# Will this change to a Trainium2 kernel pass its check?

The kernel runs 3 model parts in a row (wan, longf, mobilellm) on the 8 cores of one Trainium2 chip. It is written with Tile and Bass and kept as a source tree under src/, which a build step joins into one file. The check builds it, runs it in the instruction-level simulator with the race detector on, and compares the outputs with a reference. The source before the change passes.

## The change

~~~diff
--- a/src/common/exchange.py
+++ b/src/common/exchange.py
@@ -29,7 +29,7 @@
 class Net:
     def __init__(self, tc):
         self.tc, self.nc, self.open, self.shared = tc, tc.nc, {}, {}
-        self.lines, self.turn, self.pairs = 0, 0, [[], []]
+        self.lines, self.turn, self.pairs, self.owed = 0, 0, [[], []], []
     def _peer(self, arm, rank, to, n):
         p = get_cc_xor_peer_info(arm.logical, rank ^ to, node_id_4=arm.node_id_4)
         return dict(pid=p.peer_pid, routing_id=p.peer_routing_id, dma_engine_mask=_mask(p.peer_dma_mask, n))
@@ -70,7 +70,10 @@
             engine.clobber_nop([engine.lower_ap(d if _is_ap(d) else d[:]) for d in t.dsts])
             engine.nop().then_inc(here, 1)
         t.dsts = []
+    def owe(self, name):
+        self.owed.append(name)
     def retire(self, engine, *names):
+        names, self.owed = [*self.owed, *names], []
         ts = [self.open.pop(name) for name in names]
         srcs, gone = [s for t in ts for s in t.srcs], self.local(f"gone_{engine.engine.name}")
         with self.tc.tile_critical(done={(gone, 1): srcs}):
--- a/src/common/softmax.py
+++ b/src/common/softmax.py
@@ -15,12 +15,14 @@
     nc = ctx.nc
     nc.vector.reciprocal(st[:, 3:4], st[:, 2:3])
     nc.vector.tensor_scalar(p, p, st[:, 3:4], None, op0=ALU.mult)
-def flip(ctx, ring, p, blocks, out, copy):
+def transposes(ctx, ring, p, blocks):
     nc, m, n = ctx.nc, p.shape[0], blocks[0][1]
     ps = ctx.banks.take(ring, (128, len(blocks), m), BF16)
     for b, (a, _) in enumerate(blocks):
         nc.tensor.transpose(ps[:n, b, :], p[:, a:a + n], ctx.consts.ident[:m, :m])
-    copy(out, ps[:n, :, :])
+    return ps[:n, :, :]
+def flip(ctx, ring, p, blocks, out, copy):
+    copy(out, transposes(ctx, ring, p, blocks))
 def masked_scores(ctx, ps, q, keys, mask):
     nc, m = ctx.nc, ps.shape[0]
     for k, at, n in keys:
--- a/src/wan/attention.py
+++ b/src/wan/attention.py
@@ -1,13 +1,13 @@
 from src.common.matmul import accumulate
 from src.common.order import pipeline
-from src.common.softmax import divide, exponents, flip
+from src.common.softmax import divide, exponents, transposes
 from src.common.types import F32
 from src.common.vectors import wide
 from src.wan.config import HEADS, T
-S, TR, AV = (4, 6), (3,), (2,)
+S, TR, AV = (4, 6), (2, 3), (1,)
 def attend(ctx, keys, values, mix):
     nc, a, vec = ctx.nc, ctx.arena, ctx.vecs["wan"]
-    q, rq, ps, p, pT, st, out = a["qT"], a["rq"], {}, {}, {}, {}, {}
+    q, rq, ps, p, flipped, pT, st, out = a["qT"], a["rq"], {}, {}, {}, {}, {}, {}
     def scores(u):
         t, i = divmod(u, HEADS)
         ps[u] = ctx.banks.take(S, (128, 1024), F32)
@@ -19,8 +19,10 @@
         exponents(ctx, ps[u][:], p[u][:], st[u], rq[:, t:t + 1])
     def turn(u):
         divide(ctx, p[u][:], st[u])
+        flipped[u] = transposes(ctx, TR, p[u][:], [(128 * b, 128) for b in range(8)])
+    def copy(u):
         pT[u] = a.next("pT")
-        flip(ctx, TR, p[u][:], [(128 * b, 128) for b in range(8)], pT[u][:], nc.vector.tensor_copy if u % 3 == 2 else nc.scalar.copy)
+        (nc.vector.tensor_copy if u % 3 == 2 else nc.scalar.copy)(pT[u][:], flipped[u])
     def sums(u):
         t, i = divmod(u, HEADS)
         g, j = divmod(i, 4)
@@ -32,5 +34,5 @@
         if i in (3, 5):
             g, n = i // 4, i % 4 + 1
             nc.vector.tensor_add(mix[t][:, 4 * g:4 * g + n, :], out[g][:, 0:n, :], wide(vec.col("b_v", 4 * g, n), 128))
-    yield from pipeline(2 * HEADS, (0, scores), (1, weights), (2, turn), (4, keep), (3, sums))
+    yield from pipeline(2 * HEADS, (5, keep), (0, scores), (4, sums), (1, weights), (2, turn), (3, copy))
 
--- a/src/wan/layer.py
+++ b/src/wan/layer.py
@@ -26,8 +26,6 @@
     for t in range(2):
         ln1.residual(ctx, t, res[t])
         yield
-    start.source_products(ctx)
-    yield
 def keys(ctx, fetch_more):
     a, nc, vec = ctx.arena, ctx.nc, ctx.vecs["early"]
     sq, sums = a.next("sq"), []
@@ -40,10 +38,8 @@
     t = proj.post_key_sums(ctx, "kstat", sq, "kstat", "kstat_in")
     ctx.stream.hold(ctx.net, t)
     ctx.stream.ahead(2)
-    start.memory_rows(ctx)
+    start.more_vectors(ctx)
     start.source_vectors(ctx)
-    ctx.stream.ahead(3)
-    start.more_vectors(ctx)
     fetch_more()
     yield
     rk = a.next("rk")
@@ -71,14 +67,18 @@
     yield
 def source_positions(ctx):
     yield from start.memory(ctx)
+    start.source_products(ctx)
+    yield
     yield from source.project(ctx)
     ctx.source_sent = source.send(ctx)
+    yield
 def before_out(ctx):
     yield from mod.land(ctx, 24, ctx.nc.tensor)
     mod.biases(ctx)
     yield
+def source_norm(ctx):
     yield from source.finish(ctx, ctx.source_sent)
-    ctx.net.retire(ctx.nc.vector, "source")
+    ctx.net.owe("source")
     yield
 def run(ctx, clear_first, fetch_more, prepare, half_done):
     a, net, nc = ctx.arena, ctx.net, ctx.nc
@@ -88,27 +88,27 @@
     k, v, small = keys(ctx, fetch_more), values(ctx, clear_first), after_keys(ctx, res)
     play((k, 1), (small, 1), (k, HEADS + 1), (small, 1), (v, 2), (k, None), (v, None), (small, 1), (queries(ctx), None), (small, None))
     ctx.stream.hold(net, ctx.arrivals[-1])
-    drain(mod.own_part(ctx, ["w_mod_b.0", "w_mod_b.1"]), source_positions(ctx))
     ctx.vecs["wan"].turn(TURN)
     proj.query_scale(ctx, "q", ctx.q_sums, a["qstat"], a["qstat_in"], a["rq"])
-    pieces = before_out(ctx)
+    own, pieces, gate, keep = mod.own_part(ctx, ["w_mod_b.0", "w_mod_b.1"]), source_positions(ctx), before_out(ctx), source_norm(ctx)
     for t in ctx.arrivals[:3]:
         net.land(t, nc.tensor)
     k_tiles = [a["k_own"], *ctx.k_in]
     v_rows = [v[:, t, :] for v in (a["v_own"], *ctx.v_in) for t in range(2)]
     mix, xb, cq, stat, stat_in, rc = ([a.next(n) for _ in range(2)] for n in ("mixT", "x1", "cqT", "cstat", "cstat_in", "rc"))
     look = attention.attend(ctx, k_tiles, v_rows, mix)
-    out = [reduce.attention_out(ctx, t, "w_o", mix[t], xb[t], "in_o", half_res=res[t], scale=2, bias_row=0) for t in range(2)]
+    out = [reduce.attention_out(ctx, t, ((0,), (0, 1))[t], "w_o", mix[t], xb[t], "in_o", half_res=res[t], scale=2, bias_row=0) for t in range(2)]
     query = [cross.queries(ctx, t, xb[t], cq[t], stat[t], stat_in[t]) for t in range(2)]
     play((look, 3))
     for t in ctx.arrivals[3:]:
         net.land(t, nc.tensor)
-    play((look, 1), (pieces, 1), (look, 1), (pieces, 1), (look, 1), (pieces, 1), (look, 3), (pieces, 1), (look, 1), (pieces, None), (out[0], 1), (look, 1), (out[0], 1), (look, 1), (out[0], 1), (look, 1), (out[0], 1), (look, 1),
-         (out[0], 1), (look, 1), (out[0], 1), (look, None), (out[0], 1), (query[0], 1))
+    play((look, 2), (own, 2), (look, 1), (own, None), (pieces, 1), (look, 1), (pieces, 2), (look, 1), (pieces, 2), (look, 1), (pieces, 1), (look, 1),
+         (pieces, 1), (look, 1), (gate, None), (pieces, 1), (look, 1), (pieces, 1), (out[0], 1), (look, 1), (pieces, 1), (out[0], 1), (look, 1), (pieces, None), (out[0], 1), (look, 1),
+         (out[0], 1), (look, 1), (keep, 1), (out[0], 1), (look, None), (keep, 1), (out[0], 1), (keep, None), (out[0], 1), (query[0], 1))
     net.retire(nc.tensor, "k_near", "k_far", "k_hop", "v_near", "v_far", "v_hop")
     mix2, xb2 = [a.next("mixT") for _ in range(2)], [a.next("x2") for _ in range(2)]
     seek = [cross.attend(ctx, t, cq[t], stat[t], stat_in[t], rc[t], mix2[t]) for t in range(2)]
-    out2 = [reduce.attention_out(ctx, t, "w_co", mix2[t], xb2[t], "in_co", res=xb[t], bias_row=2) for t in range(2)]
+    out2 = [reduce.attention_out(ctx, t, (0, 1), "w_co", mix2[t], xb2[t], "in_co", res=xb[t], bias_row=2) for t in range(2)]
     h2 = [a.next("h2T") for _ in range(2)]
     norm = [ffn.norm(ctx, xb2[t], h2[t]) for t in range(2)]
     play((query[0], 1), (out[1], 1), (query[0], 2), (out[1], 1), (query[0], 1), (out[1], 1), (seek[0], 1), (out[1], 1), (seek[0], 3),
--- a/src/wan/mod.py
+++ b/src/wan/mod.py
@@ -41,7 +41,7 @@
     nc.vector.tensor_add(a["mods"][:, at:at + RANKS * n], ps[:], ctx.vecs["b_mod"].col("b_mod", at, RANKS * n))
     i = 0 if at == 0 else 1
     nc.vector.tensor_scalar(a["mod_plus"][:, i, :], mod(ctx, 3 * i + 1, 0, KT), 1.0, None, op0=ALU.add)
-    ctx.net.retire(nc.vector, f"mod{n}")
+    ctx.net.owe(f"mod{n}")
     yield
 def biases(ctx):
     nc, a, vec = ctx.nc, ctx.arena, ctx.vecs["wan"]
--- a/src/wan/plan.py
+++ b/src/wan/plan.py
@@ -11,17 +11,17 @@
         Buf("b_vrows", (72, 128), BF16, s, s), Buf("b_vcols", (128, 72), F32, s, "w_att"),
         Buf("e_vrows", (24, 128), BF16, s, "w_mod"), Buf("e_vcols", (128, 24), F32, s, "w_q"),
         Buf("w_vrows", (96, 128), BF16, s, "w_mem"), Buf("w_vcols", (128, 96), F32, s, "w_down"),
-        Buf("s_vrows", (8, 128), BF16, s, "w_mem"), Buf("s_vcols", (128, 8), F32, s, "w_mem"),
-        Buf("bg", (128, 12), F32, s, "w_q"), Buf("gg", (128, 2), F32, s, "w_mem"), Buf("bg_source", (128, 2), F32, s, "w_mem"),
+        Buf("s_vrows", (8, 128), BF16, s, "w_att"), Buf("s_vcols", (128, 8), F32, s, "w_att"),
+        Buf("bg", (128, 12), F32, s, "w_q"), Buf("gg", (128, 2), F32, s, "w_att"), Buf("bg_source", (128, 2), F32, s, "w_att"),
         Buf("mod_own", (128, 6), F32, s, "w_att", copies=2), Buf("mod_rows", (6, 128), F32, s, "w_att", copies=2),
         Buf("mods_rows", (48, 128), F32, s, "w_att", copies=2), Buf("mods", (128, 72), F32, s, "w_down"),
         Buf("mod_plus", (128, 2, KT), F32, s, "w_up"), Buf("mod_bias", (128, 3, KT), F32, s, "w_down"),
         *(Buf(f"x_rows{t}", (128, 1536), BF16, s, "w_q") for t in range(2)), Buf("hello", (1, 8), F32, s, "m_out", copies=2), Buf("n_rows", (128, 2, 1536), BF16, s, "w_mod"),
         Buf("bn", (128, 2, 3, 6), F32, s, s), Buf("mv", (128, 2, 2), F32, s, s),
         Buf("nT", (128, 2, KT, 128), BF16, s, "w_mod"),
-        Buf("mem_rows", (128, 2, 1536), BF16, s, "w_mem"), Buf("memT", (128, KT, MEM), BF16, "w_q", "w_mem"),
+        Buf("memT", (128, KT, MEM), BF16, "w_att", "w_att"),
         Buf("ck_part", (128, 2, MEM), BF16, "w_mem", "w_att"), Buf("cv_part", (128, 2, 192), BF16, "w_mem", "w_att"),
-        Buf("ck_sq", (128, 2, MEM), BF16, "w_mem", "w_mem"), Buf("ck_sum", (1, MEM), F32, "w_mem", "w_att"), Buf("ck_sums", (8, MEM), F32, s, "w_att"),
+        Buf("ck_sq", (128, 2, MEM), BF16, "w_att", "w_att"), Buf("ck_sum", (1, MEM), F32, "w_mem", "w_att"), Buf("ck_sums", (8, MEM), F32, s, "w_att"),
         Buf("x0h", (128, KT, 128), BF16, s, "w_cross", copies=2), Buf("x2h", (128, 2, KT, 128), BF16, "w_up", "l_in"),
         Buf("hT", (128, 2, KT, 128), BF16, "w_mod", "w_q"),
         Buf("cs_rows", (128, 2, 2, 64), BF16, s, "w_kv"), Buf("cs_twice", (128, 2, 2, 128), BF16, s, "w_kv"),
@@ -44,7 +44,7 @@
         Buf("in_o", (128, 4, 128), BF16, "w_q", "w_cross", copies=6),
         Buf("in_co", (128, 4, 128), BF16, "w_att", "w_up", copies=6),
         Buf("in_down", (128, 4, 128), BF16, "w_ln2", "l_qkv", copies=6),
-        Buf("cqT", (128, 6, 128), BF16, "w_att", "w_ln2", copies=2), Buf("csq", (128, 6, 128), BF16, "w_att", "w_cross", copies=1),
+        Buf("cqT", (128, 6, 128), BF16, "w_cross", "w_ln2", copies=2), Buf("csq", (128, 6, 128), BF16, "w_cross", "w_cross", copies=1),
         Buf("cstat", (128, 1), F32, s, "w_down", copies=2), Buf("cstat_in", (128, 1), F32, s, "w_down", copies=2),
         Buf("rc", (128, 1), F32, s, "w_down", copies=2),
         Buf("mean", (128, 128), F32, "w_ln2", "w_up", copies=2), Buf("rstd", (128, 128), F32, "w_ln2", "w_up", copies=2),
@@ -64,6 +64,7 @@
     for c in range(2):
         at = bass.ds(rank * 768 + 3072 + 384 * c, 384)
         out.append(Load(f"w_mod_b.{c}", ((0, 128, (12, 384)), None, tall(ins["wan_w_mod"], at))))
+    out.append(Load("w_mem", ((0, 128, (2, 1536)), None, ins["wan_mem"].rearrange("(t p) d -> p t d", p=128))))
     out.append(Load("w_ckv", ((0, 128, (12, 192)), None, tall(ins["wan_w_ck"], slice(0, 192))),
                     ((12 * 192, 128, (12, 192)), None, tall(ins["wan_w_cv"], slice(0, 192)))))
     for w in ("w_o", "w_cq", "w_co"):
--- a/src/wan/proj.py
+++ b/src/wan/proj.py
@@ -41,7 +41,7 @@
     nc, a = ctx.nc, ctx.arena
     ctx.net.land(t, nc.vector)
     nc.vector.tensor_add(out[:], a[stat][:], a[stat_in][:])
-    ctx.net.retire(nc.vector, name)
+    ctx.net.owe(name)
     rsqrt(ctx, out[:], out[:], D, EPS)
 def row_sums(ctx, ring, name, sq, stat, stat_in, tokens):
     nc = ctx.nc
@@ -54,7 +54,7 @@
     nc = ctx.nc
     ctx.net.land(t, nc.vector)
     nc.vector.tensor_add(out[:], stat[:], stat_in[:])
-    ctx.net.retire(nc.vector, name)
+    ctx.net.owe(name)
     rsqrt(ctx, out[:], out[:], D, EPS, factor=SCALE)
 def values(ctx, weight, src, out):
     nc = ctx.nc
--- a/src/wan/reduce.py
+++ b/src/wan/reduce.py
@@ -2,11 +2,10 @@
 from src.common.residual import share_and_add
 from src.common.types import ACT, F32
 from src.wan.mod import mod
-ACC = (0, 1)
-def attention_out(ctx, t, weight, mix, xb, recv, half_res=None, res=None, scale=None, bias_row=0):
+def attention_out(ctx, t, ring, weight, mix, xb, recv, half_res=None, res=None, scale=None, bias_row=0):
     nc, bias = ctx.nc, ctx.arena["mod_bias"]
     def product(c):
-        ps = ctx.banks.take(ACC, (128, 4, 128), F32)
+        ps = ctx.banks.take(ring, (128, 4, 128), F32)
         for j in range(4):
             m = 4 * c + j
             w, at = ctx.stream.get(f"{weight}.{m // 6}", shape=(6, 768)), 128 * (m % 6)
--- a/src/wan/source.py
+++ b/src/wan/source.py
@@ -3,7 +3,7 @@
 from src.common.norms import rsqrt
 from src.common.types import ACT, F32
 from src.wan.config import D, EPS, KT, MEM
-ACC = (0, 1, 2, 3)
+ACC = (0,)
 COLS = 192
 def project(ctx):
     nc, a, vec = ctx.nc, ctx.arena, ctx.vecs["source"]
@@ -18,6 +18,7 @@
     ps = ctx.banks.take(ACC, (1, MEM), F32)
     accumulate(nc, ps[:], [(ctx.consts.ones[:n, 0:1], sq[:n, j, :]) for j, n in enumerate((128, 64))])
     nc.vector.tensor_copy(a["ck_sum"][:], ps[:])
+    yield
     for t in range(2):
         ps = ctx.banks.take(ACC, (128, COLS), F32)
         accumulate(nc, ps[:], [(mem[:, k, 128 * t:128 * t + 128], wv[:, k, :]) for k in range(KT)])
@@ -41,7 +42,7 @@
 def finish(ctx, sent):
     nc, a = ctx.nc, ctx.arena
     ctx.net.land(sent, nc.vector)
-    ps = ctx.banks.take((3,), (128, MEM), F32)
+    ps = ctx.banks.take(ACC, (128, MEM), F32)
     nc.tensor.matmul(ps[:], ctx.consts.exact_ones[:RANKS, :], a["ck_sums"][:], start=True, stop=True)
     rk = a.next("rk")
     rsqrt(ctx, rk[:], ps[:], D, EPS)
--- a/src/wan/start.py
+++ b/src/wan/start.py
@@ -2,11 +2,11 @@
 from src.common.transpose import rows_to_cols
 from src.common.vectors import Vectors
 from src.wan.config import KT
-RING = (4, 5, 6, 7)
+RING, BESIDE = (4, 5, 6, 7), (0,)
 def tokens(ctx):
     for t in range(2):
         x = ctx.arena[f"x_rows{t}"]
-        fetch(ctx, ctx.nc.sync, f"x{t}", [(x[:], ctx.ins["wan_x"][128 * t:128 * t + 128, :])], [x])
+        fetch(ctx, ctx.nc.scalar, f"x{t}", [(x[:], ctx.ins["wan_x"][128 * t:128 * t + 128, :])], [x])
 def inputs(ctx):
     nc, a, ins = ctx.nc, ctx.arena, ctx.ins
     fetch(ctx, nc.scalar, "cond", [(a["cond_rows"][:], ins["wan_cond"].rearrange("o (t p) -> (o t) p", p=128))], [a["cond_rows"]])
@@ -26,7 +26,7 @@
     ctx.nc.vector.tensor_mul(ctx.arena["bg"][:, 0:12], v.col("b_q", 0, 12), v.col("g_qn", 0, 12))
 def source_products(ctx):
     nc, a, v = ctx.nc, ctx.arena, ctx.vecs["source"]
-    v.turn(RING)
+    v.turn(BESIDE)
     nc.vector.tensor_mul(a["gg"][:], v.col("g_ckn", 0, 2), v.col("g_cqn", 0, 2))
     nc.vector.tensor_mul(a["bg_source"][:], v.col("b_ck", 0, 2), a["gg"][:])
 def rotary(ctx):
@@ -39,13 +39,11 @@
         out = a[("cosT", "sinT")[i]]
         for t in range(2):
             rows_to_cols(ctx, RING, twice[:, i, t, :], 1, lambda k0, n, ps: nc.vector.tensor_copy(out[:, 128 * t:128 * t + 128], ps[:, 0, :]))
-def memory_rows(ctx):
-    rows = ctx.arena["mem_rows"]
-    fetch(ctx, ctx.nc.sync, "mem", [(rows[:], ctx.ins["wan_mem"].rearrange("(t p) d -> p t d", p=128))], [rows])
 def memory(ctx):
-    nc, a = ctx.nc, ctx.arena
+    nc, rows = ctx.nc, ctx.stream.get("w_mem", shape=(2, 1536))
     for t in range(2):
-        cols = a["memT"][:, :, 128 * t:128 * t + 128]
-        rows_to_cols(ctx, RING, a["mem_rows"][:, t], KT, lambda k0, n, ps: nc.scalar.copy(cols[:, k0:k0 + n, :], ps[:, :, :]), 6)
-        yield
+        for part in range(2):
+            cols = ctx.arena["memT"][:, 6 * part:6 * part + 6, 128 * t:128 * t + 128]
+            rows_to_cols(ctx, BESIDE, rows[:, t, 768 * part:768 * part + 768], 6, lambda k0, n, ps: nc.scalar.copy(cols, ps[:, :, :]), 6)
+            yield
 
~~~

## Review

The change moves memory, source projection and semaphore retirement in the wan layer, and replaces retire by owe in several places. What does run in src/wan/layer.py do?

~~~text
$ cat -n src/wan/layer.py | sed -n '80,150p'
80	    yield from source.finish(ctx, ctx.source_sent)
81	    ctx.net.retire(ctx.nc.vector, "source")
82	    yield
83	def run(ctx, clear_first, fetch_more, prepare, half_done):
84	    a, net, nc = ctx.arena, ctx.net, ctx.nc
85	    ctx.k_in, ctx.v_in, ctx.sums = [a.next("k_in") for _ in range(3)], [a.next("v_in") for _ in range(3)], {}
86	    res = [a.next("x0h") for _ in range(2)]
87	    begin(ctx)
88	    k, v, small = keys(ctx, fetch_more), values(ctx, clear_first), after_keys(ctx, res)
89	    play((k, 1), (small, 1), (k, HEADS + 1), (small, 1), (v, 2), (k, None), (v, None), (small, 1), (queries(ctx), None), (small, None))
90	    ctx.stream.hold(net, ctx.arrivals[-1])
91	    drain(mod.own_part(ctx, ["w_mod_b.0", "w_mod_b.1"]), source_positions(ctx))
92	    ctx.vecs["wan"].turn(TURN)
93	    proj.query_scale(ctx, "q", ctx.q_sums, a["qstat"], a["qstat_in"], a["rq"])
94	    pieces = before_out(ctx)
95	    for t in ctx.arrivals[:3]:
96	        net.land(t, nc.tensor)
97	    k_tiles = [a["k_own"], *ctx.k_in]
98	    v_rows = [v[:, t, :] for v in (a["v_own"], *ctx.v_in) for t in range(2)]
99	    mix, xb, cq, stat, stat_in, rc = ([a.next(n) for _ in range(2)] for n in ("mixT", "x1", "cqT", "cstat", "cstat_in", "rc"))
100	    look = attention.attend(ctx, k_tiles, v_rows, mix)
101	    out = [reduce.attention_out(ctx, t, "w_o", mix[t], xb[t], "in_o", half_res=res[t], scale=2, bias_row=0) for t in range(2)]
102	    query = [cross.queries(ctx, t, xb[t], cq[t], stat[t], stat_in[t]) for t in range(2)]
103	    play((look, 3))
104	    for t in ctx.arrivals[3:]:
105	        net.land(t, nc.tensor)
106	    play((look, 1), (pieces, 1), (look, 1), (pieces, 1), (look, 1), (pieces, 1), (look, 3), (pieces, 1), (look, 1), (pieces, None), (out[0], 1), (look, 1), (out[0], 1), (look, 1), (out[0], 1), (look, 1), (out[0], 1), (look, 1),
107	         (out[0], 1), (look, 1), (out[0], 1), (look, None), (out[0], 1), (query[0], 1))
108	    net.retire(nc.tensor, "k_near", "k_far", "k_hop", "v_near", "v_far", "v_hop")
109	    mix2, xb2 = [a.next("mixT") for _ in range(2)], [a.next("x2") for _ in range(2)]
110	    seek = [cross.attend(ctx, t, cq[t], stat[t], stat_in[t], rc[t], mix2[t]) for t in range(2)]
111	    out2 = [reduce.attention_out(ctx, t, "w_co", mix2[t], xb2[t], "in_co", res=xb[t], bias_row=2) for t in range(2)]
112	    h2 = [a.next("h2T") for _ in range(2)]
113	    norm = [ffn.norm(ctx, xb2[t], h2[t]) for t in range(2)]
114	    play((query[0], 1), (out[1], 1), (query[0], 2), (out[1], 1), (query[0], 1), (out[1], 1), (seek[0], 1), (out[1], 1), (seek[0], 3),
115	         (out[1], 1), (seek[0], 1), (out[1], 1), (seek[0], 1), (out[1], 1), (query[1], 1), (seek[0], 1), (query[1], 2), (seek[0], None),
116	         (out2[0], 1), (query[1], 1), (out2[0], 1), (query[1], 1), (out2[0], 1), (seek[1], 1), (out2[0], 1),
117	         (seek[1], 3), (out2[0], 1), (seek[1], 1), (out2[0], 1), (seek[1], 1), (out2[0], 1), (norm[0], 1), (seek[1], 1), (norm[0], 1),
118	         (seek[1], None), (out2[1], 1), (norm[0], 2), (out2[1], 1), (norm[0], 1), (out2[1], 1), (norm[0], 1), (out2[1], 1),
119	         (norm[0], 1))
120	    up = [ffn.up(ctx, t, h2[t]) for t in range(2)]
121	    play((up[0], 1), (out2[1], 2), (up[0], 1), (out2[1], 1), (norm[1], 1), (up[0], 1), (norm[1], 3),
122	         (up[0], 1), (norm[1], None), (up[0], None), (up[1], 1), (ffn.halve(ctx, 0, xb2[0]), None), (prepare, 1),
123	         (up[1], 1), (ffn.halve(ctx, 1, xb2[1]), None), (prepare, None), (up[1], None))
124	    down = ffn.down(ctx, half_done)
125	    play((down, 6))
126	    return down
~~~

Which files are in src/, so that the arena can be opened?

~~~text
$ wc -l src/*
     1 src/NAME
   206 src/build.py
    69 src/common/arena.py
    41 src/common/consts.py
    15 src/common/context.py
   109 src/common/exchange.py
     5 src/common/fetch.py
     6 src/common/matmul.py
    36 src/common/norms.py
    19 src/common/order.py
    11 src/common/pipeline.py
     7 src/common/rank0.py
    20 src/common/residual.py
    28 src/common/softmax.py
    52 src/common/stream.py
     9 src/common/tables.py
     9 src/common/transpose.py
     6 src/common/types.py
    28 src/common/vectors.py
    39 src/longf/attention.py
    17 src/longf/config.py
    21 src/longf/handover.py
    38 src/longf/layer.py
    17 src/longf/output.py
    36 src/longf/plan.py
    42 src/longf/qkv.py
    24 src/longf/start.py
    57 src/longf/sublayer.py
    11 src/main.py
    38 src/mobilellm/attention.py
    16 src/mobilellm/config.py
    44 src/mobilellm/handover.py
    53 src/mobilellm/layer.py
    45 src/mobilellm/plan.py
    60 src/mobilellm/qkv.py
    24 src/mobilellm/start.py
    97 src/mobilellm/sublayer.py
    52 src/schedule.py
    35 src/wan/attention.py
    22 src/wan/config.py
    74 src/wan/cross.py
    78 src/wan/ffn.py
   126 src/wan/layer.py
    26 src/wan/ln1.py
    53 src/wan/mod.py
    19 src/wan/output.py
    82 src/wan/plan.py
    67 src/wan/proj.py
    25 src/wan/reduce.py
    52 src/wan/source.py
    50 src/wan/start.py
  2117 total
~~~

How does src/common/arena.py turn the stage bounds of src/wan/plan.py into addresses?

~~~text
$ cat -n src/common/arena.py | sed -n '1,80p'
1	from dataclasses import dataclass
2	from concourse import mybir
3	BANK = 2048
4	LIMIT = 212_800
5	@dataclass(frozen=True)
6	class Buf:
7	    name: str
8	    shape: tuple
9	    dtype: object
10	    first: str
11	    last: str
12	    copies: int = 1
13	    @property
14	    def slot_bytes(self):
15	        n = 1
16	        for d in self.shape[1:]:
17	            n *= d
18	        return -(-n * mybir.dt.size(self.dtype) // 32) * 32
19	    @property
20	    def bytes(self):
21	        return self.slot_bytes * self.copies
22	def place(bufs, stages):
23	    at = {s: i for i, s in enumerate(stages)}
24	    span = {b.name: (at[b.first], at[b.last]) for b in bufs}
25	    long = lambda b: 1 + span[b.name][1] - span[b.name][0]
26	    for key in (lambda b: -b.bytes * long(b), lambda b: -b.bytes * long(b) ** 2, lambda b: -b.bytes * long(b) ** 0.5,
27	                lambda b: (-long(b), -b.bytes), lambda b: -b.bytes, lambda b: (span[b.name][0], -b.bytes)):
28	        placed, lost = _lowest(sorted(bufs, key=key), span)
29	        if not lost:
30	            return placed
31	    raise AssertionError(f"SBUF plan: no room for {lost}")
32	def _lowest(bufs, span):
33	    placed = {}
34	    for b in bufs:
35	        lo, hi = span[b.name]
36	        assert lo <= hi, b.name
37	        taken = sorted((placed[o.name], placed[o.name] + o.bytes) for o in bufs
38	                       if o.name in placed and span[o.name][0] <= hi and lo <= span[o.name][1])
39	        off = 0
40	        for a, z in taken:
41	            if off + b.bytes <= a:
42	                break
43	            off = max(off, z)
44	        if off + b.bytes > LIMIT:
45	            return placed, b.name
46	        placed[b.name] = off
47	    return placed, None
48	class Arena:
49	    def __init__(self, pool, bufs, stages):
50	        self.pool, self.bufs = pool, {b.name: b for b in bufs}
51	        assert len(self.bufs) == len(bufs), "two buffers of one name"
52	        self.offsets, self.made, self.turn = place(bufs, stages), {}, {}
53	    def __getitem__(self, name):
54	        if name not in self.made:
55	            self.made[name] = self.next(name)
56	        return self.made[name]
57	    def next(self, name):
58	        b = self.bufs[name]
59	        turn = self.turn[name] = self.turn.get(name, -1) + 1
60	        off = self.offsets[name] + b.slot_bytes * (turn % b.copies)
61	        return self.pool.tile(list(b.shape), b.dtype, name=f"{name}_{turn}", offset=off)
62	class Banks:
63	    def __init__(self, pool):
64	        self.pool, self.turn, self.count = pool, {}, 0
65	    def take(self, ring, shape, dtype):
66	        turn = self.turn[ring] = self.turn.get(ring, -1) + 1
67	        self.count += 1
68	        bank = ring[turn % len(ring)]
69	        return self.pool.tile(list(shape), dtype, name=f"ps{self.count}", offset=bank * BANK)
~~~

How does src/schedule.py make the arena and its stages?

~~~text
$ cat -n src/schedule.py | sed -n '1,52p'
1	from src.common import consts
2	from src.common.arena import Arena, Banks
3	from src.common.context import Ctx
4	from src.common.exchange import Net
5	from src.common.order import chain
6	from src.common.rank0 import store
7	from src.common.stream import Stream, ring_bufs
8	from src.common.tables import Tables
9	from src.common.types import BF16
10	from src.longf import handover as longf_handover
11	from src.longf import layer as longf
12	from src.longf import output as longf_output
13	from src.longf import plan as longf_plan
14	from src.longf import qkv as longf_qkv
15	from src.longf import start as longf_start
16	from src.mobilellm import handover as mobilellm_handover
17	from src.mobilellm import layer as mobilellm
18	from src.mobilellm import plan as mobilellm_plan
19	from src.mobilellm import start as mobilellm_start
20	from src.wan import layer as wan
21	from src.wan import output as wan_output
22	from src.wan import plan as wan_plan
23	from src.wan import start as wan_start
24	def run(tc, ins, outs, sbuf, psum):
25	    nc = tc.nc
26	    stages = wan_plan.STAGES + longf_plan.STAGES + mobilellm_plan.STAGES
27	    arena = Arena(sbuf, [*ring_bufs(stages, "w_cross"), *consts.bufs(stages), *wan_plan.bufs(), *longf_plan.bufs(stages[0]), *mobilellm_plan.bufs(stages[0])], stages)
28	    ctx = Ctx(nc, tc, ins, outs, arena, Banks(psum))
29	    ctx.net, ctx.tables = Net(tc), Tables(nc)
30	    holds = [nc.dram_tensor(f"y{i}_hold", shape, BF16) for i, shape in enumerate(([1024, 1536], [640, 768]))]
31	    with tc.manual_schedule():
32	        wan_start.tokens(ctx)
33	        ctx.rank = nc.partition_id()
34	        ctx.stream = Stream(tc, arena, wan_plan.loads(ins, ctx.rank) + longf_plan.loads(ins) + mobilellm_plan.loads(ins), "w_up.4")
35	        ctx.consts = consts.Consts(ctx)
36	        handed = []
37	        rest = wan.run(ctx, lambda c: (longf_qkv.halo_buffers(c), mobilellm.clear_first(c)), lambda: (longf_start.fetches(ctx), mobilellm_start.fetches(ctx)),
38	                chain(longf.prepare(ctx), mobilellm.prepare(ctx)), lambda: handed.append(longf_handover.send(ctx)))
39	        mobilellm.clear_shares(ctx)
40	        longf.run(ctx, handed[0], chain(rest, wan_output.rows(ctx)), lambda: handed.append(mobilellm_handover.send_columns(ctx)))
41	        longf_output.rows(ctx)
42	        rows = mobilellm_handover.send_rows(ctx)
43	        h = mobilellm_handover.columns(ctx, handed[1])
44	        held = wan_output.send(ctx, holds[0]), longf_output.send(ctx, holds[1])
45	        def stores():
46	            ctx.stream.ahead(99)
47	            for i, t in enumerate(held):
48	                ctx.net.land(t, nc.sync)
49	                store(ctx, outs[i][:, :], holds[i][:, :])
50	        mobilellm.run(ctx, h, rows, stores)
51	        mobilellm.store_rows(ctx)
52	    ctx.net.retire(nc.sync, *list(ctx.net.open))
~~~

How does src/wan/source.py split project, send and finish into yields, and which tiles and banks does each piece hold while attention runs beside it?

~~~text
$ cat -n src/wan/source.py | sed -n '1,52p'
1	from src.common.exchange import RANKS, Send
2	from src.common.matmul import accumulate
3	from src.common.norms import rsqrt
4	from src.common.types import ACT, F32
5	from src.wan.config import D, EPS, KT, MEM
6	ACC = (0, 1, 2, 3)
7	COLS = 192
8	def project(ctx):
9	    nc, a, vec = ctx.nc, ctx.arena, ctx.vecs["source"]
10	    mem, ck, cv, sq = a["memT"], a["ck_part"], a["cv_part"], a["ck_sq"]
11	    wk, wv = ctx.stream.get("w_ckv", shape=(12, COLS)), ctx.stream.get("w_ckv", 12 * COLS, shape=(12, COLS))
12	    for j, n in enumerate((128, 64)):
13	        ps = ctx.banks.take(ACC, (128, MEM), F32)
14	        accumulate(nc, ps[:n], [(wk[:, k, 128 * j:128 * j + n], mem[:, k, :]) for k in range(KT)])
15	        nc.scalar.activation(ck[:n, j, :], ps[:n], ACT.Identity, bias=a["bg_source"][:n, j:j + 1], scale=a["gg"][:n, j:j + 1])
16	        nc.scalar.activation(sq[:n, j, :], ps[:n], ACT.Square, bias=vec.col("b_ck", j)[:n])
17	        yield
18	    ps = ctx.banks.take(ACC, (1, MEM), F32)
19	    accumulate(nc, ps[:], [(ctx.consts.ones[:n, 0:1], sq[:n, j, :]) for j, n in enumerate((128, 64))])
20	    nc.vector.tensor_copy(a["ck_sum"][:], ps[:])
21	    for t in range(2):
22	        ps = ctx.banks.take(ACC, (128, COLS), F32)
23	        accumulate(nc, ps[:], [(mem[:, k, 128 * t:128 * t + 128], wv[:, k, :]) for k in range(KT)])
24	        nc.scalar.copy(cv[:, t, :], ps[:])
25	        yield
26	def send(ctx):
27	    a = ctx.arena
28	    ck, cv, sums = a["ck"], a["cv"], a["ck_sums"]
29	    def table(r):
30	        side, block = divmod(r, 4)
31	        out = [Send(q, sums[r:r + 1, :], a["ck_sum"][:], 1) for q in range(RANKS)]
32	        for g in range(4):
33	            to = 2 * g + side
34	            for j in range(3):
35	                head, half = divmod(3 * block + j, 2)
36	                rows = slice(64 * (j % 2), 64 * (j % 2) + 64)
37	                out.append(Send(to, ck[64 * half:64 * half + 64, head, :], a["ck_part"][rows, j // 2, :], 4))
38	            out += [Send(to, cv[:, t, COLS * block:COLS * block + COLS], a["cv_part"][:, t, :], 8) for t in range(2)]
39	        return out
40	    return ctx.net.post("source", table, [ck, cv, sums], [a["ck_part"], a["cv_part"], a["ck_sum"]])
41	def finish(ctx, sent):
42	    nc, a = ctx.nc, ctx.arena
43	    ctx.net.land(sent, nc.vector)
44	    ps = ctx.banks.take((3,), (128, MEM), F32)
45	    nc.tensor.matmul(ps[:], ctx.consts.exact_ones[:RANKS, :], a["ck_sums"][:], start=True, stop=True)
46	    rk = a.next("rk")
47	    rsqrt(ctx, rk[:], ps[:], D, EPS)
48	    yield
49	    for j in range(3):
50	        rows = a["ck"][:, 2 * j:2 * j + 2, :]
51	        nc.vector.tensor_mul(rows, rows, rk[:].unsqueeze(1).broadcast_to([128, 2, MEM]))
52	        yield
~~~

How does src/wan/attention.py take banks and yield in the old order, so that the new pipeline stages and the copy step can be compared?

~~~text
$ cat -n src/wan/attention.py | sed -n '1,35p'
1	from src.common.matmul import accumulate
2	from src.common.order import pipeline
3	from src.common.softmax import divide, exponents, flip
4	from src.common.types import F32
5	from src.common.vectors import wide
6	from src.wan.config import HEADS, T
7	S, TR, AV = (4, 6), (3,), (2,)
8	def attend(ctx, keys, values, mix):
9	    nc, a, vec = ctx.nc, ctx.arena, ctx.vecs["wan"]
10	    q, rq, ps, p, pT, st, out = a["qT"], a["rq"], {}, {}, {}, {}, {}
11	    def scores(u):
12	        t, i = divmod(u, HEADS)
13	        ps[u] = ctx.banks.take(S, (128, 1024), F32)
14	        for b, k in enumerate(keys):
15	            nc.tensor.matmul(ps[u][:, T * b:T * b + T], q[:, i, 128 * t:128 * t + 128], k[:, i, :], start=True, stop=True)
16	    def weights(u):
17	        t = u // HEADS
18	        p[u], st[u] = a.next("p"), a.next("st")
19	        exponents(ctx, ps[u][:], p[u][:], st[u], rq[:, t:t + 1])
20	    def turn(u):
21	        divide(ctx, p[u][:], st[u])
22	        pT[u] = a.next("pT")
23	        flip(ctx, TR, p[u][:], [(128 * b, 128) for b in range(8)], pT[u][:], nc.vector.tensor_copy if u % 3 == 2 else nc.scalar.copy)
24	    def sums(u):
25	        t, i = divmod(u, HEADS)
26	        g, j = divmod(i, 4)
27	        if j == 0:
28	            out[g] = ctx.banks.take(AV, (128, 4, 128), F32)
29	        accumulate(nc, out[g][:, j, :], [(v[:, 128 * i:128 * i + 128], pT[u][:, b, :]) for b, v in enumerate(values)])
30	    def keep(u):
31	        t, i = divmod(u, HEADS)
32	        if i in (3, 5):
33	            g, n = i // 4, i % 4 + 1
34	            nc.vector.tensor_add(mix[t][:, 4 * g:4 * g + n, :], out[g][:, 0:n, :], wide(vec.col("b_v", 4 * g, n), 128))
35	    yield from pipeline(2 * HEADS, (0, scores), (1, weights), (2, turn), (4, keep), (3, sums))
~~~

How do play, drain, chain and pipeline in src/common/order.py order the stages, above all a stage with delay 5 listed before the stage with delay 0?

~~~text
$ cat -n src/common/order.py | sed -n '1,19p'
1	def drain(*stages):
2	    for s in stages:
3	        for _ in s:
4	            pass
5	def chain(*stages):
6	    for s in stages:
7	        yield from s
8	def play(*steps):
9	    for stage, n in steps:
10	        if n is None:
11	            drain(stage)
12	        for _ in range(n or 0):
13	            next(stage, None)
14	def pipeline(n, *steps):
15	    for i in range(n + max(skew for skew, _ in steps)):
16	        for skew, work in steps:
17	            if 0 <= i - skew < n:
18	                work(i - skew)
19	        yield
~~~

In src/wan/reduce.py, does the product of one step stay unread in its bank across a yield, where pieces and keep also take bank 0?

~~~text
$ cat -n src/wan/reduce.py | sed -n '1,25p'
1	from src.common.matmul import accumulate
2	from src.common.residual import share_and_add
3	from src.common.types import ACT, F32
4	from src.wan.mod import mod
5	ACC = (0, 1)
6	def attention_out(ctx, t, weight, mix, xb, recv, half_res=None, res=None, scale=None, bias_row=0):
7	    nc, bias = ctx.nc, ctx.arena["mod_bias"]
8	    def product(c):
9	        ps = ctx.banks.take(ACC, (128, 4, 128), F32)
10	        for j in range(4):
11	            m = 4 * c + j
12	            w, at = ctx.stream.get(f"{weight}.{m // 6}", shape=(6, 768)), 128 * (m % 6)
13	            accumulate(nc, ps[:, j, :], [(w[:, i, at:at + 128], mix[:, i, :]) for i in range(6)]
14	                       + ([(ctx.consts.half[:], res[:, m, :])] if res is not None else []))
15	        return ps
16	    def finish(c, part, ps):
17	        for j in range(4):
18	            m = 4 * c + j
19	            nc.scalar.activation(part[:, j, :], ps[:, j, :], ACT.Identity, bias=bias[:, bias_row, m:m + 1],
20	                                 scale=1.0 if scale is None else mod(ctx, scale, m))
21	        if half_res is not None:
22	            nc.vector.tensor_add(part[:], part[:], half_res[:, 4 * c:4 * c + 4, :])
23	    def add(c, part, got):
24	        nc.vector.tensor_add(xb[:, 4 * c:4 * c + 4, :], part[:], got[:])
25	    yield from share_and_add(ctx, f"{weight}{t}", "part", recv, 3, product, finish, add)
~~~

The bank question waits on share_and_add, which reduce.py imports from src/common/residual.py. In which step does share_and_add read the product bank, before its yield or after?

~~~text
$ cat -n src/common/residual.py | sed -n '1,20p'
1	def share_and_add(ctx, name, part_buf, recv_buf, chunks, product, finish, add, lag=3):
2	    net, lines, sent, late = ctx.net, ctx.net.pair_lines(chunks), [], None
3	    def send(c, ps):
4	        part, recv = ctx.arena.next(part_buf), ctx.arena.next(recv_buf)
5	        finish(c, part, ps)
6	        sent.append((part, recv, net.swap(f"{name}.{c}", recv, part, lines[c])))
7	    def join(c):
8	        part, recv, t = sent[c]
9	        net.land(t, ctx.nc.vector)
10	        add(c, part, recv)
11	    for c in range(chunks + 1 + lag):
12	        ps = product(c) if c < chunks else None
13	        if late is not None:
14	            send(c - 1, late)
15	        late = ps
16	        if c > lag:
17	            join(c - lag - 1)
18	        if c == chunks + lag:
19	            net.retire(ctx.nc.vector, *(f"{name}.{i}" for i in range(chunks)))
20	        yield
~~~

residual.py lines 12 to 15 run product(c) before send(c-1), so out[0] with ring (0,) takes bank 0 while the former product is unread; piece 10 of source_positions takes it too. What do docs/ say on reusing an offset before the old tile is read?

~~~text
$ grep -rnE 'offset=|[Rr]elease[sd]?.*(tile|slot)|(tile|slot).*[Rr]elease|deadlock|stale|program order' docs
(library or docs, not printed)
~~~

The docs grep pointed to docs/trainium-docs/programming-models/02-tile.md lines 48 to 65 and 246 for offsets and releases. Does a new tile wait for accesses of an overlapping tile that come later in the program, or does the build refuse them?

~~~text
$ cat -n docs/trainium-docs/programming-models/02-tile.md | sed -n '44,90p'
(library or docs, not printed)
~~~

02-tile.md line 48 answered that, with offset=, Tile holds back a tile's first write until whatever was written before it on the same bytes has been used for the last time. Piece 10 then waits on an activation placed behind its own scalar copy. Does manual_schedule keep the written order on each engine, so that no reordering resolves this?

~~~text
$ grep -rnE manual_schedule docs/trainium-docs/programming-models/02-tile.md
(library or docs, not printed)
~~~

02-tile.md line 184 answered that a manual region without an engine list keeps the written order on every engine; src/schedule.py line 31 gives no list. A cycle on bank 0 follows. Left open are the SBUF placement, the sync order and the owed retires. Does the check stop on that cycle?

## Verdict

1. The change puts source_positions into attention and gives source.project, start.memory and out[0] the same PSUM bank 0. Before, these pieces were drained before attention, and reduce.py line 5 used banks 0 and 1.
2. Its yields are four in memory, one after source_products, two in the j loop, the new one after ck_sum, two in the t loop, one after send. The new play line has taken nine (1+2+2+1+1+1+1) when out[0] first runs; the tenth, t = 1 of project, follows.
3. residual.py lines 12 to 15 read a product in the step after it is made. So product(0) is unread in bank 0 when piece ten takes bank 0.
4. 02-tile.md line 48: the first write waits for the earlier tile's last use, the scalar activations of finish(0) (reduce.py line 19). These follow piece ten's scalar.copy (source.py line 24), which waits for piece ten's matmuls. Line 184 and schedule.py line 31 keep the written order, so the matmuls, copy and activations wait in a ring.
5. product(1) before finish(0) alone closes no ring: the activations need product(0) and nothing of product(1). The first keep step follows out[0]'s fourth step, which sends the last product, so it is closed. In attention, keep before sums guards bank 1.
6. Open, weighed lower: SBUF placement with cqT made early, the sync order of w_mem, late owed retires.

Forecast: deadlock.

## The check

~~~text
tile_stack_wan_longf_mobilellm.py: 49 modules, 1967 lines
E   concourse.bass_interp.DeadlockException: Deadlock detected!
E   Tile ps83_6148 (needed by I-6149, InstMatmult from src/common/matmul.py:4) is waiting for a slot of tag 'offset=0 bytes=2048 bufs=1 align_bytes=32' of pool 'banks' (bufs=1); all of that tag's slots are held by ps81_6092.
E   If the tiles on a line above must be live at the same time, raise bufs= for their tag or give some of them another tag.
E   If tiles on the same bytes must be live at the same time, give one of them other bytes, for example with offset= or a larger ring window.
Core 0 deadlocked waiting for tile slot ps83_6148 (space=PSUM, bytes=262144, tag=Some("offset=0 bytes=2048 bufs=1 align_bytes=32_banks_98")) in I-6149
(cores stuck: [0]; every core's waits and its program are in check.log)
1 failed
~~~

## Finding the cause

The check stopped at the build: ps83, needed by a matmul of src/common/matmul.py line 4, waits for bank 0 held by ps81. Which instructions that wait, and which source lines, does check.log give?

~~~text
$ grep -rnE 'ps8[0-9]_|waiting|blocked|reduce\.py|source\.py' check.log
2:Core 0, ins I-6150, InstMatmult from src/common/matmul.py:4 deadlocked waiting for instruction I-6149, InstMatmult from src/common/matmul.py:4 to start in instruction I-6150
3:Core 0, ins I-6151, InstMatmult from src/common/matmul.py:4 deadlocked waiting for instruction I-6150, InstMatmult from src/common/matmul.py:4 to start in instruction I-6151
4:Core 0, ins I-6152, InstMatmult from src/common/matmul.py:4 deadlocked waiting for instruction I-6151, InstMatmult from src/common/matmul.py:4 to start in instruction I-6152
5:Core 0, ins I-6153, InstMatmult from src/common/matmul.py:4 deadlocked waiting for instruction I-6152, InstMatmult from src/common/matmul.py:4 to start in instruction I-6153
6:Core 0, ins I-6154, InstMatmult from src/common/matmul.py:4 deadlocked waiting for instruction I-6153, InstMatmult from src/common/matmul.py:4 to start in instruction I-6154
7:Core 0, ins I-6155, InstMatmult from src/common/matmul.py:4 deadlocked waiting for instruction I-6154, InstMatmult from src/common/matmul.py:4 to start in instruction I-6155
8:Core 0, ins I-6156, InstMatmult from src/common/matmul.py:4 deadlocked waiting for instruction I-6155, InstMatmult from src/common/matmul.py:4 to start in instruction I-6156
9:Core 0, ins I-6157, InstMatmult from src/common/matmul.py:4 deadlocked waiting for instruction I-6156, InstMatmult from src/common/matmul.py:4 to start in instruction I-6157
10:Core 0, ins I-6158, InstMatmult from src/common/matmul.py:4 deadlocked waiting for instruction I-6157, InstMatmult from src/common/matmul.py:4 to start in instruction I-6158
11:Core 0, ins I-6159, InstMatmult from src/common/matmul.py:4 deadlocked waiting for instruction I-6158, InstMatmult from src/common/matmul.py:4 to start in instruction I-6159
12:Core 0, ins I-6160, InstMatmult from src/common/matmul.py:4 deadlocked waiting for instruction I-6159, InstMatmult from src/common/matmul.py:4 to start in instruction I-6160
13:Core 0, ins I-6161, InstTensorCopy from src/wan/source.py:25 deadlocked waiting for instruction I-6160, InstMatmult from src/common/matmul.py:4 to complete in instruction I-6161
14:Core 0, ins I-6163, InstMatmult from src/common/matmul.py:4 deadlocked waiting for instruction I-6149, InstMatmult from src/common/matmul.py:4 to start in instruction I-6163
15:Core 0, ins I-6163, InstMatmult from src/common/matmul.py:4 deadlocked waiting for instruction I-6160, InstMatmult from src/common/matmul.py:4 to start in instruction I-6163
16:Core 0, ins I-6164, InstMatmult from src/common/matmul.py:4 deadlocked waiting for instruction I-6163, InstMatmult from src/common/matmul.py:4 to start in instruction I-6164
17:Core 0, ins I-6164, InstMatmult from src/common/matmul.py:4 deadlocked waiting for instruction I-6149, InstMatmult from src/common/matmul.py:4 to start in instruction I-6164
[cut]
~~~

Which line of the changed src/ holds the play list, with its pieces and out[0] steps, and which yields does src/wan/layer.py now contain?

~~~text
$ grep -rnE 'pieces|yield|out\[0\]' src/wan/layer.py
25:    yield
28:        yield
36:    yield from proj.heads(ctx, "w_k", lambda k: a["hT"][:, :, k, :], lambda i: vec.col("g_kn", i), lambda i: a["bg"][:, 6 + i:7 + i],
44:    yield
51:    yield
54:    yield from proj.values(ctx, "w_v", lambda t, k: a["hT"][:, t, k, :], a["v_own"])
57:    yield
63:    yield from proj.heads(ctx, "w_q", lambda k: a["hT"][:, :, k, :], lambda i: vec.col("g_qn", i), lambda i: a["bg"][:, i:i + 1],
67:    yield
69:    yield from start.memory(ctx)
71:    yield
72:    yield from source.project(ctx)
74:    yield
76:    yield from mod.land(ctx, 24, ctx.nc.tensor)
78:    yield
80:    yield from source.finish(ctx, ctx.source_sent)
82:    yield
93:    own, pieces, gate, keep = mod.own_part(ctx, ["w_mod_b.0", "w_mod_b.1"]), source_positions(ctx), before_out(ctx), source_norm(ctx)
105:    play((look, 2), (own, 2), (look, 1), (own, None), (pieces, 1), (look, 1), (pieces, 2), (look, 1), (pieces, 2), (look, 1), (pieces, 1), (look, 1),
106:         (pieces, 1), (look, 1), (gate, None), (pieces, 1), (look, 1), (pieces, 1), (out[0], 1), (look, 1), (pieces, 1), (out[0], 1), (look, 1), (pieces, None), (out[0], 1), (look, 1),
107:         (out[0], 1), (look, 1), (keep, 1), (out[0], 1), (look, None), (keep, 1), (out[0], 1), (keep, None), (out[0], 1), (query[0], 1))
~~~

The log shows twelve matmuls, I-6149 to I-6160, then the tensor copy I-6161 from src/wan/source.py line 25 waiting for the last of them. The layer view gave the play list at lines 105 to 107. Is line 25 the copy of the last t step, with one bank per yield?

~~~text
$ cat -n src/wan/source.py | sed -n '8,28p'
8	def project(ctx):
9	    nc, a, vec = ctx.nc, ctx.arena, ctx.vecs["source"]
10	    mem, ck, cv, sq = a["memT"], a["ck_part"], a["cv_part"], a["ck_sq"]
11	    wk, wv = ctx.stream.get("w_ckv", shape=(12, COLS)), ctx.stream.get("w_ckv", 12 * COLS, shape=(12, COLS))
12	    for j, n in enumerate((128, 64)):
13	        ps = ctx.banks.take(ACC, (128, MEM), F32)
14	        accumulate(nc, ps[:n], [(wk[:, k, 128 * j:128 * j + n], mem[:, k, :]) for k in range(KT)])
15	        nc.scalar.activation(ck[:n, j, :], ps[:n], ACT.Identity, bias=a["bg_source"][:n, j:j + 1], scale=a["gg"][:n, j:j + 1])
16	        nc.scalar.activation(sq[:n, j, :], ps[:n], ACT.Square, bias=vec.col("b_ck", j)[:n])
17	        yield
18	    ps = ctx.banks.take(ACC, (1, MEM), F32)
19	    accumulate(nc, ps[:], [(ctx.consts.ones[:n, 0:1], sq[:n, j, :]) for j, n in enumerate((128, 64))])
20	    nc.vector.tensor_copy(a["ck_sum"][:], ps[:])
21	    yield
22	    for t in range(2):
23	        ps = ctx.banks.take(ACC, (128, COLS), F32)
24	        accumulate(nc, ps[:], [(mem[:, k, 128 * t:128 * t + 128], wv[:, k, :]) for k in range(KT)])
25	        nc.scalar.copy(cv[:, t, :], ps[:])
26	        yield
27	def send(ctx):
28	    a = ctx.arena
~~~

For the holder, does check.log name an activation of src/wan/reduce.py that waits behind that copy, which would close the ring?

~~~text
$ grep -rnE 'I-6161, InstTensorCopy.* to (start|complete)|InstActivation from src/wan/reduce.py:(18|19|20).*(I-6161|start|complete)' check.log
13:Core 0, ins I-6161, InstTensorCopy from src/wan/source.py:25 deadlocked waiting for instruction I-6160, InstMatmult from src/common/matmul.py:4 to complete in instruction I-6161
95:Core 0, ins I-6194, InstActivation from src/wan/reduce.py:18 deadlocked waiting for instruction I-6161, InstTensorCopy from src/wan/source.py:25 to start in instruction I-6194
96:Core 0, ins I-6195, InstActivation from src/wan/reduce.py:18 deadlocked waiting for instruction I-6194, InstActivation from src/wan/reduce.py:18 to start in instruction I-6195
97:Core 0, ins I-6196, InstActivation from src/wan/reduce.py:18 deadlocked waiting for instruction I-6194, InstActivation from src/wan/reduce.py:18 to start in instruction I-6196
98:Core 0, ins I-6196, InstActivation from src/wan/reduce.py:18 deadlocked waiting for instruction I-6195, InstActivation from src/wan/reduce.py:18 to start in instruction I-6196
99:Core 0, ins I-6197, InstActivation from src/wan/reduce.py:18 deadlocked waiting for instruction I-6194, InstActivation from src/wan/reduce.py:18 to start in instruction I-6197
100:Core 0, ins I-6197, InstActivation from src/wan/reduce.py:18 deadlocked waiting for instruction I-6196, InstActivation from src/wan/reduce.py:18 to start in instruction I-6197
101:Core 0, ins I-6197, InstActivation from src/wan/reduce.py:18 deadlocked waiting for instruction I-6195, InstActivation from src/wan/reduce.py:18 to start in instruction I-6197
102:Core 0, ins I-6198, InstTensorTensor from src/wan/reduce.py:21 deadlocked waiting for instruction I-6197, InstActivation from src/wan/reduce.py:18 to complete in instruction I-6198
103:Core 0, ins I-6198, InstTensorTensor from src/wan/reduce.py:21 deadlocked waiting for instruction I-6194, InstActivation from src/wan/reduce.py:18 to complete in instruction I-6198
104:Core 0, ins I-6198, InstTensorTensor from src/wan/reduce.py:21 deadlocked waiting for instruction I-6196, InstActivation from src/wan/reduce.py:18 to complete in instruction I-6198
105:Core 0, ins I-6198, InstTensorTensor from src/wan/reduce.py:21 deadlocked waiting for instruction I-6195, InstActivation from src/wan/reduce.py:18 to complete in instruction I-6198
106:Core 0, ins I-26798, InstRemoteWaitInc from src/common/exchange.py:53 deadlocked waiting for instruction I-6197, InstActivation from src/wan/reduce.py:18 to complete in instruction I-26798
107:Core 0, ins I-26798, InstRemoteWaitInc from src/common/exchange.py:53 deadlocked waiting for instruction I-6194, InstActivation from src/wan/reduce.py:18 to complete in instruction I-26798
108:Core 0, ins I-26798, InstRemoteWaitInc from src/common/exchange.py:53 deadlocked waiting for instruction I-6196, InstActivation from src/wan/reduce.py:18 to complete in instruction I-26798
110:Core 0, ins I-26798, InstRemoteWaitInc from src/common/exchange.py:53 deadlocked waiting for instruction I-6195, InstActivation from src/wan/reduce.py:18 to complete in instruction I-26798
[cut]
~~~

What does src/wan/layer.py hold at lines 66 to 108 now, so that the yields of pieces and the exact play line can be read?

~~~text
$ cat -n src/wan/layer.py | sed -n '66,108p'
66	    ctx.arrivals = [*ctx.net.forward(ctx.k_sent), *ctx.net.forward(ctx.v_sent)]
67	    yield
68	def source_positions(ctx):
69	    yield from start.memory(ctx)
70	    start.source_products(ctx)
71	    yield
72	    yield from source.project(ctx)
73	    ctx.source_sent = source.send(ctx)
74	    yield
75	def before_out(ctx):
76	    yield from mod.land(ctx, 24, ctx.nc.tensor)
77	    mod.biases(ctx)
78	    yield
79	def source_norm(ctx):
80	    yield from source.finish(ctx, ctx.source_sent)
81	    ctx.net.owe("source")
82	    yield
83	def run(ctx, clear_first, fetch_more, prepare, half_done):
84	    a, net, nc = ctx.arena, ctx.net, ctx.nc
85	    ctx.k_in, ctx.v_in, ctx.sums = [a.next("k_in") for _ in range(3)], [a.next("v_in") for _ in range(3)], {}
86	    res = [a.next("x0h") for _ in range(2)]
87	    begin(ctx)
88	    k, v, small = keys(ctx, fetch_more), values(ctx, clear_first), after_keys(ctx, res)
89	    play((k, 1), (small, 1), (k, HEADS + 1), (small, 1), (v, 2), (k, None), (v, None), (small, 1), (queries(ctx), None), (small, None))
90	    ctx.stream.hold(net, ctx.arrivals[-1])
91	    ctx.vecs["wan"].turn(TURN)
92	    proj.query_scale(ctx, "q", ctx.q_sums, a["qstat"], a["qstat_in"], a["rq"])
93	    own, pieces, gate, keep = mod.own_part(ctx, ["w_mod_b.0", "w_mod_b.1"]), source_positions(ctx), before_out(ctx), source_norm(ctx)
94	    for t in ctx.arrivals[:3]:
95	        net.land(t, nc.tensor)
96	    k_tiles = [a["k_own"], *ctx.k_in]
97	    v_rows = [v[:, t, :] for v in (a["v_own"], *ctx.v_in) for t in range(2)]
98	    mix, xb, cq, stat, stat_in, rc = ([a.next(n) for _ in range(2)] for n in ("mixT", "x1", "cqT", "cstat", "cstat_in", "rc"))
99	    look = attention.attend(ctx, k_tiles, v_rows, mix)
100	    out = [reduce.attention_out(ctx, t, ((0,), (0, 1))[t], "w_o", mix[t], xb[t], "in_o", half_res=res[t], scale=2, bias_row=0) for t in range(2)]
101	    query = [cross.queries(ctx, t, xb[t], cq[t], stat[t], stat_in[t]) for t in range(2)]
102	    play((look, 3))
103	    for t in ctx.arrivals[3:]:
104	        net.land(t, nc.tensor)
105	    play((look, 2), (own, 2), (look, 1), (own, None), (pieces, 1), (look, 1), (pieces, 2), (look, 1), (pieces, 2), (look, 1), (pieces, 1), (look, 1),
106	         (pieces, 1), (look, 1), (gate, None), (pieces, 1), (look, 1), (pieces, 1), (out[0], 1), (look, 1), (pieces, 1), (out[0], 1), (look, 1), (pieces, None), (out[0], 1), (look, 1),
107	         (out[0], 1), (look, 1), (keep, 1), (out[0], 1), (look, None), (keep, 1), (out[0], 1), (keep, None), (out[0], 1), (query[0], 1))
108	    net.retire(nc.tensor, "k_near", "k_far", "k_hop", "v_near", "v_far", "v_hop")
~~~

The pieces of layer.py begin with start.memory. Does the memory function of src/wan/start.py, as changed, yield once for each of two parts of two row tiles?

~~~text
$ cat -n src/wan/start.py | sed -n '26,49p'
26	    ctx.nc.vector.tensor_mul(ctx.arena["bg"][:, 0:12], v.col("b_q", 0, 12), v.col("g_qn", 0, 12))
27	def source_products(ctx):
28	    nc, a, v = ctx.nc, ctx.arena, ctx.vecs["source"]
29	    v.turn(BESIDE)
30	    nc.vector.tensor_mul(a["gg"][:], v.col("g_ckn", 0, 2), v.col("g_cqn", 0, 2))
31	    nc.vector.tensor_mul(a["bg_source"][:], v.col("b_ck", 0, 2), a["gg"][:])
32	def rotary(ctx):
33	    nc, a = ctx.nc, ctx.arena
34	    rows, twice = a["cs_rows"], a["cs_twice"]
35	    for i in range(2):
36	        dup = twice[:, i].rearrange("p t (e two) -> p t e two", two=2)
37	        nc.gpsimd.tensor_copy(dup, rows[:, i].unsqueeze(3).broadcast_to([128, 2, 64, 2]))
38	    for i in range(2):
39	        out = a[("cosT", "sinT")[i]]
40	        for t in range(2):
41	            rows_to_cols(ctx, RING, twice[:, i, t, :], 1, lambda k0, n, ps: nc.vector.tensor_copy(out[:, 128 * t:128 * t + 128], ps[:, 0, :]))
42	def memory(ctx):
43	    nc, rows = ctx.nc, ctx.stream.get("w_mem", shape=(2, 1536))
44	    for t in range(2):
45	        for part in range(2):
46	            cols = ctx.arena["memT"][:, 6 * part:6 * part + 6, 128 * t:128 * t + 128]
47	            rows_to_cols(ctx, BESIDE, rows[:, t, 768 * part:768 * part + 768], 6, lambda k0, n, ps: nc.scalar.copy(cols, ps[:, :, :]), 6)
48	            yield
~~~

Line 25 of src/wan/source.py is the copy of the t loop with one bank and one yield per t. The log answered that the activation I-6194 of src/wan/reduce.py line 18 waits for that copy I-6161 to start, which closes the ring. Does running the tenth piece before out[0] remove it?

The message names ps83 in bank 0, needed by matmul I-6149, and ps81, which holds the bank. I-6149 to I-6160 are the twelve matmuls of the tenth piece of source_positions, t = 1 of source.project, followed by the copy I-6161 (source.py line 25). ps81 is likely product(0) of out[0], also in bank 0. share_and_add reads it a step later, in the activations from I-6194 (reduce.py line 18), which wait behind I-6161. So I-6149 waits for I-6194, that for I-6161, and that for I-6160, which waits behind I-6149. The pieces are 4 + 1 + 2 + 1 + 2 before send; nine have run at the first out[0] step of layer.py line 106. The yield added at source.py line 21, with that play line, left the tenth piece after it.

~~~diff
--- a/src/wan/layer.py
+++ b/src/wan/layer.py
@@ -103,7 +103,7 @@
     for t in ctx.arrivals[3:]:
         net.land(t, nc.tensor)
     play((look, 2), (own, 2), (look, 1), (own, None), (pieces, 1), (look, 1), (pieces, 2), (look, 1), (pieces, 2), (look, 1), (pieces, 1), (look, 1),
-         (pieces, 1), (look, 1), (gate, None), (pieces, 1), (look, 1), (pieces, 1), (out[0], 1), (look, 1), (pieces, 1), (out[0], 1), (look, 1), (pieces, None), (out[0], 1), (look, 1),
+         (pieces, 1), (look, 1), (gate, None), (pieces, 1), (look, 1), (pieces, 2), (out[0], 1), (look, 1), (pieces, 1), (out[0], 1), (look, 1), (pieces, None), (out[0], 1), (look, 1),
          (out[0], 1), (look, 1), (keep, 1), (out[0], 1), (look, None), (keep, 1), (out[0], 1), (keep, None), (out[0], 1), (query[0], 1))
     net.retire(nc.tensor, "k_near", "k_far", "k_hop", "v_near", "v_far", "v_hop")
     mix2, xb2 = [a.next("mixT") for _ in range(2)], [a.next("x2") for _ in range(2)]
~~~

The build likely passes: the tenth piece fills and empties bank 0 before product(0) takes it, and the piece between the first two out[0] steps is the send, which takes no bank. The run likely passes too; the SBUF placement and the owed retires remain unproven.

~~~text
tile_stack_wan_longf_mobilellm.py: 49 modules, 1967 lines
Relative error of output 0 in the simulator: 4.532e-03
Relative error of output 1 in the simulator: 6.809e-03
Relative error of output 2 in the simulator: 7.194e-03
1 passed
~~~

## Why

The changed kernel deadlocks in Tile's scheduler at the build, over PSUM bank 0, which out[0] with ring (0,) shares with source.project. In layer.py line 106 the tenth piece, t = 1 of source.project, followed the first out[0] step. Its first matmul I-6149 needed ps83, but ps81, likely product(0), held the bank. The activations that read product(0), from I-6194 (reduce.py line 18), waited behind copy I-6161 (source.py line 25), that copy for matmul I-6160, and I-6160, through the matmuls before it, for I-6149. The patch ran the tenth piece before out[0], which also moved the send forward, and the check passed.

In these runs, a source.project piece on bank 0 between out[0]'s first product and the activations that read it failed, while finishing source.project before out[0] began held.

Read before the verdict: src/wan/layer.py:80-150, src/common/arena.py:1-80, src/schedule.py:1-52, src/wan/source.py:1-52, src/wan/attention.py:1-35, src/common/order.py:1-19, src/wan/reduce.py:1-25, src/common/residual.py:1-20, docs/trainium-docs/programming-models/02-tile.md:44-90.
